# Will this change to a Trainium2 kernel pass its check?

The kernel runs 3 model parts in a row (sdxl, openelm, qwen317) on the 8 cores of one Trainium2 chip. It is written with Tile and Bass and kept as a source tree under src/, which a build step joins into one file. The check builds it, runs it in the instruction-level simulator with the race detector on, and compares the outputs with a reference. The source before the change passes.

## The change

~~~diff
--- /dev/null
+++ b/src/common/outputs.py
@@ -0,0 +1,20 @@
+from concourse import mybir
+from concourse.replica_groups import get_cc_xor_peer_info
+from src.common.exchange import ALL
+ARMS = 256
+def peer_of_arm(arm):
+    rank, node = arm.logical % 8, int(arm) // 128
+    return rank, rank and get_cc_xor_peer_info(arm.logical, rank, node_id_4=node)
+def to_rank_zero(k, name, dst, src):
+    with k.tc.collective(replica_groups=ALL, shared_outs=[dst[:]], sems=1, stream=name) as cc:
+        (recv,) = cc.sems
+        for arm in k.tc.SwitchCoreId([mybir.EngineType.Pool], n=ARMS):
+            rank, peer = peer_of_arm(arm)
+            if rank:
+                cc.remote_dma(dst[:, rank, :], src[:], remote_sem=recv, pid=peer.peer_pid, routing_id=peer.peer_routing_id,
+                              dma_engine_mask=peer.peer_dma_mask)
+            else:
+                cc.wait_entry_barrier(synchronizes=[])
+                engines = [get_cc_xor_peer_info(arm.logical + r, r, node_id_4=int(arm) // 128).peer_dma_mask.bit_count() for r in range(1, 8)]
+                cc.wait_inc(recv, sum(engines), acquire=[dst[:]])
+
--- a/src/main.py
+++ b/src/main.py
@@ -21,9 +21,9 @@
     for table in (consts.REGIONS, s_plan.REGIONS, e_plan.REGIONS, q_plan.REGIONS):
         t.place_all(table)
     stream = Stream(k, s_loads.loads(k) | e_loads.loads(k) | q_loads.loads(k))
-    stream.go("x", "qkv", "mem", "wo")
+    stream.go("x", "qkv", "mem", "wo", "wcq")
+    consts.make(k)
     setup.load(k, tables.small_loads(k))
-    consts.make(k)
     k.pool.memset(t["mixS"][:], 0.0)
     intake.run(k)
     consts.make_more(k)
@@ -31,9 +31,10 @@
     with section(k, "self") as s:
         attn.run(s, ln1.run(s))
     attn.exchange(k)
+    k.pool.memset(t["y0R"][:], 0.0)
     cross_kv.run(k)
     cross_kv.exchange(k)
-    stream.go("wcq", "wco", "gate", hold=["mixR", "ckR", "cvR"])
+    stream.go("wco", "gate", hold=["mixR", "ckR", "cvR"])
     rows.run(k)
     ffn.gather(k)
     stream.go("up", "down", "e_qkv", "e_wo", hold=["h3R"])
@@ -42,16 +43,18 @@
     hand_over.run(k)
     e_qkv.exchange(k)
     hand_over.copy_out(k)
-    stream.go("e_up", "e_down", hold=["kvR", "y0R"])
+    stream.go("e_up", "e_down", hold=["kvR"])
     e_attn.run(k)
     e_ffn.gather(k)
     stream.go("q_up", "q_down", hold=["e_hR"])
+    k.pool.memset(t["y1R"][:], 0.0)
     e_ffn.run(k)
     e_ffn.exchange(k)
     q_intake.run(k)
     q_ffn.gather(k)
+    k.pool.memset(t["y2R"][:], 0.0)
+    q_intake.copy_out(k)
     q_ffn.run(k)
     q_ffn.exchange(k)
-    q_intake.copy_out(k)
     q_ffn.finish(k)
 
--- a/src/openelm/hand_over.py
+++ b/src/openelm/hand_over.py
@@ -1,6 +1,6 @@
-from src.common.exchange import all_gather
 from src.common.kernel import Act
 from src.common.order import section
+from src.common.outputs import to_rank_zero
 from src.openelm import qkv
 from src.openelm.rows import intake
 from src.sdxl import ffn
@@ -19,10 +19,11 @@
         s.finished(s.pool, *(t[x] for x in ("e_q5", "e_tmp", "e_tab")))
 def copy_out(k):
     t = k.t
-    all_gather(k, [(t["y0R"][:], t["y0"][:])], "outputs")
+    to_rank_zero(k, "y0", t["y0R"], t["y0"])
     out = k.outs[0].rearrange("(h r u) (c f) -> c h u r f", h=2, r=8, c=2)
     for c in range(2):
         for h in range(2):
-            p0 = 64 * c + 32 * h
-            k.act.dma_start(out=out[c, h], in_=t["y0R"][p0:p0 + 32])
+            rows = slice(64 * c + 32 * h, 64 * c + 32 * h + 32)
+            k.act.dma_start(out=out[c, h, :, 1:8], in_=t["y0R"][rows, 1:8])
+            k.act.dma_start(out=out[c, h, :, 0], in_=t["y0"][rows])
 
--- a/src/openelm/plan.py
+++ b/src/openelm/plan.py
@@ -15,7 +15,7 @@
     ("kvR", 139776, [128, 3, 256], BF16, "e_kv", "e_attn"),
     ("e_hR", 146432, [128, 8, 384], BF16, "e_ag", "e_ffn"),
     ("e_rsR", 156672, [128, 8, 384], BF16, "e_rs", "q_in"),
-    ("y1R", 166912, [128, 8, 384], BF16, "q_ag", "q_sum"),
+    ("y1R", 166912, [128, 8, 384], BF16, "e_ffn", "q_sum"),
     ("ste", 132352, [128, 32], F32, "e_in", "q_in"),
     ("e_xn", 177152, [128, 384], BF16, "e_in", "e_attn"),
     ("e_hT", 178176, [128, 12, 32], BF16, "e_in", "e_in"),
--- a/src/qwen317/ffn.py
+++ b/src/qwen317/ffn.py
@@ -3,6 +3,7 @@
 from src.common.exchange import ALL, all_gather, send
 from src.common.kernel import Act, Alu
 from src.common.order import section
+from src.common.outputs import to_rank_zero
 def gains(s):
     t = s.k.t
     src = t["q_hR"][:].rearrange("p r (j q n) -> p j q r n", j=4, q=3)
@@ -84,8 +85,10 @@
         s.finished(pe, t["identf"], t["resid"], t["permQ"], t["q_rsR"])
         s.finished(act, t["y2"], k.pair[1])
         s.finished(dve, t["y2"], k.pair[1])
-    send(k, [(t["y2R"][32 * q:32 * q + 16], t["y2"][32 * q:32 * q + 16], "repeat", "R p f -> S p R f", {}) for q in range(4)], [t["y2R"][:]])
+    to_rank_zero(k, "y2", t["y2R"], t["y2"])
     out = k.outs[2].rearrange("(r v) (q f) -> q v r f", r=8, q=4)
     for q in range(4):
-        (k.sp, k.act)[q % 2].dma_start(out=out[q], in_=t["y2R"][32 * q:32 * q + 16])
+        rows = slice(32 * q, 32 * q + 16)
+        (k.act, k.sp)[q % 2].dma_start(out=out[q, :, 0], in_=t["y2"][rows])
+        (k.sp, k.act)[q % 2].dma_start(out=out[q, :, 1:8], in_=t["y2R"][rows, 1:8])
 
--- a/src/qwen317/intake.py
+++ b/src/qwen317/intake.py
@@ -1,5 +1,5 @@
-from src.common.exchange import all_gather
 from src.common.order import section
+from src.common.outputs import to_rank_zero
 from src.common.quarter import pick, rms_turn
 from src.openelm import ffn
 PIECES = [(0, 0, 0, 0, 384), (0, 384, 1, 0, 128), (1, 0, 1, 128, 256), (1, 256, 2, 0, 256),
@@ -26,10 +26,11 @@
         s.finished(dve, *(t[x] for x in ("q_xn", "ste", "resid")), *k.pair[0:3])
 def copy_out(k):
     t = k.t
-    all_gather(k, [(t["y1R"][:], t["y1"][:])], "outputs")
+    to_rank_zero(k, "y1", t["y1R"], t["y1"])
     out = k.outs[1].rearrange("(h r v) (q f) -> q h v r f", h=2, r=8, q=4)
     for q in range(4):
         for h in range(2):
-            p0 = 32 * q + 16 * h
-            k.act.dma_start(out=out[q, h], in_=t["y1R"][p0:p0 + 16])
+            rows = slice(32 * q + 16 * h, 32 * q + 16 * h + 16)
+            k.act.dma_start(out=out[q, h, :, 1:8], in_=t["y1R"][rows, 1:8])
+            k.act.dma_start(out=out[q, h, :, 0], in_=t["y1"][rows])
 
--- a/src/qwen317/plan.py
+++ b/src/qwen317/plan.py
@@ -6,7 +6,7 @@
     ("permQ", 211136, [128, 128], BF16, "setup", "q_sum"),
     ("q_hR", 152576, [128, 8, 192], BF16, "q_ag", "q_ffn"),
     ("q_rsR", 156672, [64, 8, 512], BF16, "q_rs", "q_sum"),
-    ("y2R", 166912, [128, 8, 512], BF16, "end", "end"),
+    ("y2R", 71680, [128, 8, 512], BF16, "q_in", "end"),
     ("q_xn", 177152, [128, 512], BF16, "q_in", "q_in"),
     ("q_hS", 178176, [128, 12, 16], BF16, "q_in", "q_ag"),
     ("q_hT", 179200, [128, 16, 128], BF16, "q_ffn", "q_ffn"),
--- a/src/sdxl/plan.py
+++ b/src/sdxl/plan.py
@@ -19,7 +19,7 @@
     ("cvR", 143872, [128, 8, 160], BF16, "s_ckv", "s_rows"),
     ("h3R", 146432, [128, 8, 640], BF16, "s_ag", "s_ffn"),
     ("rsR", 156672, [128, 8, 640], BF16, "s_rs", "e_in"),
-    ("y0R", 166912, [128, 8, 640], BF16, "e_kv", "q_in"),
+    ("y0R", 166912, [128, 8, 640], BF16, "s_ckv", "e_ag"),
     *((f"x{j}", 156672 + 2560 * j, [128, 1280], BF16, "setup", "s_self") for j in range(4)),
     *((f"xn{j}", 166912 + 2560 * j, [128, 1280], BF16, "s_self", "s_self") for j in range(4)),
     ("junk", 146432, [128, 1280], BF16, "s_self", "s_self"),
~~~

## Review

The diff reorders main.py, moves consts.make before setup.load, and places three new memsets and three calls of to_rank_zero. Starting from its main.py hunks: what order of phases does src/main.py hold, and which imports name the files that define them?

~~~text
$ cat -n src/main.py | sed -n '1,60p'
1	from src.common import consts, setup
2	from src.common.kernel import Kernel
3	from src.common.order import section
4	from src.common.stream import Stream
5	from src.openelm import attn as e_attn, ffn as e_ffn, hand_over, loads as e_loads, plan as e_plan, qkv as e_qkv, tables
6	from src.qwen317 import ffn as q_ffn, intake as q_intake, loads as q_loads, plan as q_plan
7	from src.sdxl import attn, cross_kv, ffn, intake, ln1, loads as s_loads, plan as s_plan, rows
8	STEPS = ["setup", "s_self", "s_ckv", "s_mix", "s_rows", "s_ag", "s_ffn", "s_rs", "e_in", "e_kv", "e_attn", "e_ag", "e_ffn", "e_rs",
9	         "q_in", "q_ag", "q_ffn", "q_rs", "q_sum", "end"]
10	ALL8, FOUR = ("core_a", "core_b", "hbm"), ("core_a", "core_b")
11	def input_shard_spec():
12	    spec = {n: (None, FOUR) for n in ("sdxl_w_q", "sdxl_w_k", "sdxl_w_v")}
13	    for n in ("sdxl_w_ck", "sdxl_w_cv", "sdxl_w_gate", "sdxl_w_up", "openelm_w_gate", "openelm_w_up", "qwen317_w_gate", "qwen317_w_up"):
14	        spec[n] = (None, ALL8)
15	    for n in ("sdxl_w_down", "openelm_w_down", "qwen317_w_down"):
16	        spec[n] = (ALL8, None)
17	    return spec | {"sdxl_b_gate": (ALL8,), "sdxl_b_up": (ALL8,)}
18	def tile_stack_sdxl_openelm_qwen317_kernel(tc, ins, outs):
19	    k = Kernel(tc, ins, outs, STEPS)
20	    t = k.t
21	    for table in (consts.REGIONS, s_plan.REGIONS, e_plan.REGIONS, q_plan.REGIONS):
22	        t.place_all(table)
23	    stream = Stream(k, s_loads.loads(k) | e_loads.loads(k) | q_loads.loads(k))
24	    stream.go("x", "qkv", "mem", "wo")
25	    setup.load(k, tables.small_loads(k))
26	    consts.make(k)
27	    k.pool.memset(t["mixS"][:], 0.0)
28	    intake.run(k)
29	    consts.make_more(k)
30	    tables.make(k)
31	    with section(k, "self") as s:
32	        attn.run(s, ln1.run(s))
33	    attn.exchange(k)
34	    cross_kv.run(k)
35	    cross_kv.exchange(k)
36	    stream.go("wcq", "wco", "gate", hold=["mixR", "ckR", "cvR"])
37	    rows.run(k)
38	    ffn.gather(k)
39	    stream.go("up", "down", "e_qkv", "e_wo", hold=["h3R"])
40	    ffn.run(k)
41	    ffn.exchange(k)
42	    hand_over.run(k)
43	    e_qkv.exchange(k)
44	    hand_over.copy_out(k)
45	    stream.go("e_up", "e_down", hold=["kvR", "y0R"])
46	    e_attn.run(k)
47	    e_ffn.gather(k)
48	    stream.go("q_up", "q_down", hold=["e_hR"])
49	    e_ffn.run(k)
50	    e_ffn.exchange(k)
51	    q_intake.run(k)
52	    q_ffn.gather(k)
53	    q_ffn.run(k)
54	    q_ffn.exchange(k)
55	    q_intake.copy_out(k)
56	    q_ffn.finish(k)
~~~

Lines 8-9 give the step order, and lines 18-56 the phase order; the imports name plan files for sdxl, openelm and qwen317. The diff moves y0R, y1R and y2R to new bytes or steps. Following those REGIONS tables: which tiles, at which offsets and steps, are placed in the whole of src/?

~~~text
$ grep -rnE '"[a-z_]+[0-9]*", "(end|setup|[seq]_[a-z]+)"\)|^ +\*?\(+f?"[^"]+", [0-9]+' src
src/sdxl/plan.py:3:    ("s_wq", 0, [128, 10, 320], BF16, "setup", "s_self"),
src/sdxl/plan.py:4:    ("s_wk", 6400, [128, 10, 320], BF16, "setup", "s_self"),
src/sdxl/plan.py:5:    ("s_wv", 12800, [128, 10, 320], BF16, "setup", "s_self"),
src/sdxl/plan.py:6:    ("s_wckv", 19200, [128, 2, 16, 160], BF16, "setup", "s_ckv"),
src/sdxl/plan.py:7:    ("s_wo", 29440, [128, 12, 1280], BF16, "setup", "s_rows"),
src/sdxl/plan.py:8:    ("s_wcq", 60160, [128, 10, 1280], BF16, "setup", "s_rows"),
src/sdxl/plan.py:9:    ("s_wco", 85760, [128, 10, 1280], BF16, "setup", "s_rows"),
src/sdxl/plan.py:10:    ("s_wg", 0, [128, 10, 640], BF16, "s_mix", "s_ffn"),
src/sdxl/plan.py:11:    ("s_wu", 12800, [128, 10, 640], BF16, "s_mix", "s_ffn"),
src/sdxl/plan.py:12:    ("s_wdn", 111360, [128, 5, 1280], BF16, "s_ag", "s_ffn"),
src/sdxl/plan.py:13:    ("permS", 130304, [128, 128], BF16, "setup", "e_in"),
src/sdxl/plan.py:14:    ("stl", 132352, [128, 20], F32, "s_rows", "s_rows"),
src/sdxl/plan.py:15:    ("resid", 133376, [128, 640], F32, "setup", "end"),
src/sdxl/plan.py:16:    ("bias3", 135936, [128, 3, 640], BF16, "setup", "s_rows"),
src/sdxl/plan.py:17:    ("mixR", 139776, [128, 3, 256], BF16, "s_ckv", "s_rows"),
src/sdxl/plan.py:18:    ("ckR", 141312, [128, 8, 160], BF16, "s_ckv", "s_rows"),
src/sdxl/plan.py:19:    ("cvR", 143872, [128, 8, 160], BF16, "s_ckv", "s_rows"),
src/sdxl/plan.py:20:    ("h3R", 146432, [128, 8, 640], BF16, "s_ag", "s_ffn"),
src/sdxl/plan.py:21:    ("rsR", 156672, [128, 8, 640], BF16, "s_rs", "e_in"),
src/sdxl/plan.py:22:    ("y0R", 166912, [128, 8, 640], BF16, "e_kv", "q_in"),
src/sdxl/plan.py:23:    *((f"x{j}", 156672 + 2560 * j, [128, 1280], BF16, "setup", "s_self") for j in range(4)),
src/sdxl/plan.py:24:    *((f"xn{j}", 166912 + 2560 * j, [128, 1280], BF16, "s_self", "s_self") for j in range(4)),
src/sdxl/plan.py:25:    ("junk", 146432, [128, 1280], BF16, "s_self", "s_self"),
src/sdxl/plan.py:26:    ("st1", 132608, [128, 64], F32, "s_self", "s_self"),
src/sdxl/plan.py:27:    ("st2", 132864, [128, 30], F32, "s_self", "s_self"),
src/sdxl/plan.py:28:    ("hT", 177152, [128, 10, 512], BF16, "s_self", "s_self"),
src/sdxl/plan.py:29:    ("qT", 187392, [128, 3, 256], BF16, "s_self", "s_self"),
src/sdxl/plan.py:30:    ("kT", 188928, [128, 3, 512], BF16, "s_self", "s_self"),
src/sdxl/plan.py:31:    ("v", 192000, [128, 4, 320], BF16, "s_self", "s_self"),
src/sdxl/plan.py:32:    ("P", 194560, [128, 4, 512], BF16, "s_self", "s_self"),
src/sdxl/plan.py:33:    ("PT", 198656, [128, 2, 4, 256], BF16, "s_self", "s_self"),
src/sdxl/plan.py:34:    ("mixS", 202752, [128, 8, 3, 32], BF16, "setup", "s_ckv"),
src/sdxl/plan.py:35:    ("xr", 204800, [128, 640], BF16, "setup", "s_ckv"),
src/sdxl/plan.py:36:    ("mem", 111360, [128, 2048], BF16, "setup", "s_ckv"),
src/sdxl/plan.py:37:    ("memT", 115456, [128, 16, 128], BF16, "s_ckv", "s_ckv"),
src/sdxl/plan.py:38:    ("ckvS", 146432, [128, 320], BF16, "s_ckv", "s_ckv"),
src/sdxl/plan.py:39:    ("ckT", 147456, [128, 10, 128], BF16, "s_rows", "s_rows"),
src/sdxl/plan.py:40:    ("c_xn", 150016, [128, 640], BF16, "s_rows", "s_rows"),
src/sdxl/plan.py:41:    ("h2T", 151296, [128, 10, 64], BF16, "s_rows", "s_rows"),
src/sdxl/plan.py:42:    ("cq", 152576, [128, 640], BF16, "s_rows", "s_rows"),
(112 lines in all)
~~~

The output stopped at src/sdxl/plan.py:42, so the list is incomplete. It put xn0-xn3 at 166912 to 177152 in s_self, the bytes where y0R now begins in s_ckv. Which sdxl tiles after line 42 lie there in s_ckv to e_ag?

~~~text
$ cat -n src/sdxl/plan.py | sed -n '42,80p'
42	    ("cq", 152576, [128, 640], BF16, "s_rows", "s_rows"),
43	    ("cqT", 153856, [128, 10, 64], BF16, "s_rows", "s_rows"),
44	    ("cmT", 155136, [128, 10, 64], BF16, "s_rows", "s_rows"),
45	    ("cP", 194560, [128, 10, 128], BF16, "s_rows", "s_rows"),
46	    ("cPT", 197120, [128, 10, 128], BF16, "s_rows", "s_rows"),
47	    ("stc", 132864, [128, 32], F32, "s_rows", "s_rows"),
48	    ("f_xn", 177152, [128, 640], BF16, "s_rows", "s_rows"),
49	    ("h3S", 178432, [128, 10, 64], BF16, "s_rows", "s_ag"),
50	    ("hid", 187392, [128, 5, 512], BF16, "s_ffn", "s_ffn"),
51	    ("gel", 192512, [128, 2, 512], BF16, "s_ffn", "s_ffn"),
52	    *((f"rsS{m}", 194560 + 2560 * m, [128, 1280], BF16, "s_ffn", "s_rs") for m in range(4)),
53	    ("y0", 204800, [128, 640], BF16, "e_in", "e_kv"),
54	]
~~~

The diff ends y0R at e_ag and starts y1R at e_ffn in src/openelm/plan.py. Which openelm tiles lie at 166912 to 177152 or 71680 to 79872, and in which steps?

~~~text
$ cat -n src/openelm/plan.py | sed -n '1,60p'
1	from src.common.arena import F32, BF16
2	REGIONS = [
3	    ("e_wqkv", 25600, [128, 12, 1152], BF16, "s_ag", "e_in"),
4	    ("e_wo", 53248, [128, 6, 1536], BF16, "s_ag", "e_attn"),
5	    ("e_wg", 71680, [128, 12, 448], BF16, "e_kv", "e_ffn"),
6	    ("e_wu", 82432, [128, 12, 448], BF16, "e_kv", "e_ffn"),
7	    ("e_wdn", 93184, [112, 4, 1536], BF16, "e_kv", "e_ffn"),
8	    ("e_tab", 207360, [96, 4, 5, 32], F32, "s_ckv", "e_in"),
9	    ("e_mask", 209920, [128, 256], BF16, "s_ckv", "e_attn"),
10	    ("permE", 210432, [128, 128], BF16, "setup", "q_in"),
11	    ("e_cs", 210688, [96, 2, 32], BF16, "setup", "s_ckv"),
12	    ("e_g", 210816, [96, 2, 64], BF16, "setup", "s_ckv"),
13	    ("e_iq", 211072, [128, 1], F32, "setup", "s_ckv"),
14	    ("e_ik", 201728, [128, 256], F32, "s_ckv", "s_ckv"),
15	    ("kvR", 139776, [128, 3, 256], BF16, "e_kv", "e_attn"),
16	    ("e_hR", 146432, [128, 8, 384], BF16, "e_ag", "e_ffn"),
17	    ("e_rsR", 156672, [128, 8, 384], BF16, "e_rs", "q_in"),
18	    ("y1R", 166912, [128, 8, 384], BF16, "q_ag", "q_sum"),
19	    ("ste", 132352, [128, 32], F32, "e_in", "q_in"),
20	    ("e_xn", 177152, [128, 384], BF16, "e_in", "e_attn"),
21	    ("e_hT", 178176, [128, 12, 32], BF16, "e_in", "e_in"),
22	    ("e_q5", 179200, [96, 5, 64], F32, "e_in", "e_in"),
23	    ("e_tmp", 180480, [96, 4, 5, 32], F32, "e_in", "e_in"),
24	    ("e_rot", 183040, [96, 6, 64], BF16, "e_in", "e_in"),
25	    ("e_kvS", 183808, [128, 96], BF16, "e_in", "e_kv"),
26	    ("e_qT", 184064, [64, 3, 128], BF16, "e_in", "e_attn"),
27	    ("e_v", 184832, [128, 3, 2, 64], BF16, "e_attn", "e_attn"),
28	    ("e_P", 185600, [128, 3, 256], BF16, "e_attn", "e_attn"),
29	    ("e_sq", 187392, [96, 5, 64], F32, "e_in", "e_in"),
30	    ("e_PT", 187392, [128, 3, 2, 128], BF16, "e_attn", "e_attn"),
31	    ("e_mT", 188928, [128, 6, 32], BF16, "e_attn", "e_attn"),
32	    ("e_hS", 189440, [128, 12, 32], BF16, "e_attn", "e_ag"),
33	    ("e_hid", 190208, [112, 4, 256], BF16, "e_ffn", "e_ffn"),
34	    ("e_sil", 192512, [112, 2, 256], BF16, "e_ffn", "e_ffn"),
35	    *((f"e_rsS{m}", 194560 + 3072 * m, [128, 1536], BF16, "e_ffn", "e_rs") for m in range(2)),
36	    ("y1", 200704, [128, 384], BF16, "q_in", "q_ag"),
37	]
~~~

src/openelm/plan.py:5-7 puts e_wg, e_wu and e_wdn over 71680 and up until e_ffn, and y2R moves to 71680 in q_in. The sdxl tail gives y0 at 204800 until e_kv. Which qwen317 tiles share 71680 to 79872, 166912 to 173056, or y1 at 200704?

~~~text
$ cat -n src/qwen317/plan.py | sed -n '1,40p'
1	from src.common.arena import F32, BF16
2	REGIONS = [
3	    ("q_wg", 0, [128, 16, 768], BF16, "e_ag", "q_ffn"),
4	    ("q_wu", 24576, [128, 16, 768], BF16, "e_ag", "q_ffn"),
5	    ("q_wdn", 105472, [128, 6, 2048], BF16, "e_ag", "q_ffn"),
6	    ("permQ", 211136, [128, 128], BF16, "setup", "q_sum"),
7	    ("q_hR", 152576, [128, 8, 192], BF16, "q_ag", "q_ffn"),
8	    ("q_rsR", 156672, [64, 8, 512], BF16, "q_rs", "q_sum"),
9	    ("y2R", 166912, [128, 8, 512], BF16, "end", "end"),
10	    ("q_xn", 177152, [128, 512], BF16, "q_in", "q_in"),
11	    ("q_hS", 178176, [128, 12, 16], BF16, "q_in", "q_ag"),
12	    ("q_hT", 179200, [128, 16, 128], BF16, "q_ffn", "q_ffn"),
13	    ("q_sil", 183296, [128, 2, 384], BF16, "q_ffn", "q_ffn"),
14	    ("q_hn", 184832, [128, 768], BF16, "q_ffn", "q_ffn"),
15	    ("q_hid", 187392, [128, 6, 128], BF16, "q_ffn", "q_ffn"),
16	    *((f"q_rsS{n}", 194560 + 1024 * n, [128, 512], BF16, "q_ffn", "q_rs") for n in range(4)),
17	    ("y2", 201728, [128, 512], BF16, "q_sum", "end"),
18	]
~~~

The new src/common/outputs.py imports ALL from src/common/exchange.py, and the diff replaces two calls of all_gather and one of send with to_rank_zero. How do those helpers order the entry barrier, the senders and the receive semaphore that to_rank_zero now handles itself?

~~~text
$ cat -n src/common/exchange.py | sed -n '1,60p'
1	ALL = [list(range(8))]
2	def send(k, sends, acquire, stream=None):
3	    with k.tc.collective(replica_groups=ALL, shared_outs=acquire, sems=1, stream=stream) as cc:
4	        (recv,) = cc.sems
5	        inc = 0
6	        for dst, src, kind, pattern, sizes in sends:
7	            inc += cc.remote_dma_broadcast_einops(dst, src, remote_sem=recv, sizes=sizes or None, **{kind: pattern})
8	        cc.wait_inc(recv, inc, acquire=acquire)
9	def all_gather(k, pairs, stream=None):
10	    send(k, [(dst, src, "repeat", "R p f -> S p R f", {}) for dst, src in pairs], [dst for dst, _ in pairs], stream)
11	def scatter_sums(k, dst, tiles, parts):
12	    rows = 16 * parts
13	    sends = [(dst[rows * m:rows * m + rows].rearrange_multi_partition("(c t) r f -> c t r f", c=parts), src[:], "rearrange",
14	              "R (S t) (c f) -> S c t R f", dict(c=parts)) for m, src in enumerate(tiles)]
15	    send(k, sends, [dst[:]])
~~~

to_rank_zero in the diff calls wait_entry_barrier, wait_inc, remote_dma and SwitchCoreId. Where are these defined in lib/?

~~~text
$ grep -rnE 'def (wait_entry_barrier|wait_inc|remote_dma|SwitchCoreId|collective|get_cc_xor_peer_info|remote_dma_broadcast)|class .*Collective' lib/concourse
(library or docs, not printed)
~~~

src/qwen317/plan.py puts no weight tile on 71680 to 79872, and src/common/exchange.py:3-8 makes each core send and wait without a barrier call. The lib grep pointed to lib/concourse/tile.py lines 1108 and 1200. Does remote_dma wait for the entry barrier on the sender itself?

~~~text
$ cat -n lib/concourse/tile.py | sed -n '1108,1187p'
(library or docs, not printed)
~~~

lib/concourse/tile.py:1136 takes remote_dma's barrier wait from a helper whose name says once; synchronizes=[] lay outside those lines. to_rank_zero opens 256 switch arms: those of nonzero rank send, those of rank 0 wait. Where is that once-state held, and is it reset for each arm?

~~~text
$ grep -rnE '_entry_barrier_wait_once|_barrier_waited|entry_barrier_wait|_waited_arms|synchronizes' lib/concourse/tile.py
(library or docs, not printed)
~~~

The grep does not show a reset; it pointed to the helper at lib/concourse/tile.py:1416. Does the helper hold its state per switch arm or once over the whole collective?

~~~text
$ cat -n lib/concourse/tile.py | sed -n '1400,1470p'
(library or docs, not printed)
~~~

The helper holds its state per basic block (tile.py:1419-1424), so if each arm is its own block, as is likely, the remote_dma in each sending arm waits for the entry barrier. The diff also moves consts.make before setup.load. Does consts.make read or write any tile that setup.load would have to fill first?

~~~text
$ cat -n src/common/consts.py | sed -n '1,60p'
1	from src.common.arena import F32, BF16
2	from src.common.kernel import Alu
3	GROUPS = ((("sdxl_g_a", 10), ("sdxl_b_a", 10)),
4	          (("sdxl_g_c", 10), ("sdxl_b_c", 10), ("sdxl_g_m", 10), ("sdxl_b_m", 10), ("sdxl_b_gate", 5), ("sdxl_b_up", 5),
5	           ("openelm_g_a", 12), ("openelm_g_m", 12), ("qwen317_g_m", 16)))
6	VECTORS, ROWS = {}, [0, 0]
7	for _g, _names in enumerate(GROUPS):
8	    for _name, _n in _names:
9	        VECTORS[_name] = (_g, ROWS[_g], _n)
10	        ROWS[_g] += _n
11	REGIONS = [
12	    ("ident", 130048, [128, 128], BF16, "setup", "end"),
13	    ("pair2", 130560, [128, 128], F32, "setup", "end"),
14	    ("pair4", 131072, [128, 128], F32, "setup", "end"),
15	    ("vecs0", 131584, [128, 20], F32, "s_self", "s_self"),
16	    ("vecs1", 131680, [128, 90], F32, "s_rows", "end"),
17	    ("vstage0", 132096, [128, 128], BF16, "setup", "s_self"),
18	    ("vstage1", 206720, [128, 128], BF16, "setup", "s_rows"),
19	    ("epsc", 211904, [128, 2], F32, "setup", "end"),
20	    ("identf", 211968, [128, 128], F32, "setup", "end"),
21	]
22	def make(k):
23	    t, pool = k.t, k.pool
24	    identf = t["identf"]
25	    k.eps = {}
26	    for i, e in enumerate((1e-5, 1e-6)):
27	        k.eps[e] = t["epsc"][:, i:i + 1]
28	        pool.memset(k.eps[e], e)
29	    pool.memset(identf[:, :], 1.0)
30	    pool.affine_select(out=identf[:, :], in_=identf[:, :], pattern=[[-1, 128]], compare_op=Alu.is_equal, fill=0.0, base=0, channel_multiplier=1)
31	    pool.tensor_copy(t["ident"][:, :], identf[:, :])
32	def make_more(k):
33	    t, pool = k.t, k.pool
34	    identf, pair2, pair4 = t["identf"], t["pair2"], t["pair4"]
35	    pool.tensor_tensor(out=pair2[:, 0:64], in0=identf[:, 0:64], in1=identf[:, 64:128], op=Alu.add)
36	    pool.tensor_tensor(out=pair4[:, 0:32], in0=pair2[:, 0:32], in1=pair2[:, 32:64], op=Alu.add)
37	    pool.tensor_scalar(out=pair2[:, 0:64], in0=pair2[:, 0:64], scalar1=0.5, scalar2=None, op0=Alu.mult)
38	    pool.tensor_copy(pair2[:, 64:128], pair2[:, 0:64])
39	    for q in range(1, 4):
40	        pool.tensor_copy(pair4[:, 32 * q:32 * q + 32], pair4[:, 0:32])
41	    pool.tensor_copy(t["permS"][:, :].rearrange("p (c m t) -> p c m t", c=2, m=4), identf[:, :].rearrange("p (m c t) -> p c m t", m=4, c=2))
42	    pool.tensor_copy(t["permE"][:, :].rearrange("p (q m t) -> p q m t", q=4, m=2), identf[:, :].rearrange("p (m q t) -> p q m t", m=2, q=4))
43	    pool.memset(t["permQ"][:, :], 0.0)
44	    pool.tensor_copy(t["permQ"][:, :].rearrange("p (q m t) -> p q m t", q=4, m=2)[:, :, 0], identf[:, 0:64].rearrange("p (q t) -> p q t", q=4))
45	def small_loads(k, group):
46	    out, stage = [], k.t[f"vstage{group}"]
47	    for name, (g, row, n) in VECTORS.items():
48	        if g != group:
49	            continue
50	        src = k.ins[name].rearrange("(k p) -> k p", p=128)
51	        if name.startswith("openelm"):
52	            src = k.ins[name].rearrange("(q j p) -> j q p", p=128, j=3)
53	        out.append((stage, stage[row:row + n, :], src))
54	    return out
55	def turn_vectors(s, group, bank):
56	    t, n = s.k.t, ROWS[group]
57	    ps = bank.bitcast(BF16)
58	    m = s.pe.did(s.pe.eng.transpose(ps[:, 0:n], t[f"vstage{group}"][0:n, :], t["ident"][0:n, 0:n]))
59	    def copy():
60	        s.dve.wait(s.pe, m)
~~~

src/common/consts.py:22-31 touches identf, ident and epsc, and no staged load, so the early consts.make opens no read. Another hazard remains: the old send took partitions 32q to 32q+16 of y2, but to_rank_zero sends src[:]. Does the finish in src/qwen317/ffn.py write all 128 partitions of y2?

~~~text
$ cat -n src/qwen317/ffn.py | sed -n '48,91p'
48	            pe.wait(dve, hid[i // 3])
49	            inst = pe.eng.matmul(ps, t["q_hid"][:, i, :], t["q_wdn"][:, i, 512 * n:512 * n + 512], start=i == 0, stop=i == 5)
50	        c = pe.did(inst)
51	        lane, out = (dve, act)[n % 2], t[f"q_rsS{n}"]
52	        lane.wait(pe, c)
53	        s.ready(lane, lane.did(lane.eng.tensor_copy(out[:], ps) if lane is dve else lane.eng.copy(out[:], ps)), out)
54	def gather(k):
55	    t = k.t
56	    all_gather(k, [(t["q_hR"][:], t["q_hS"][:].rearrange("p a n -> p (a n)"))])
57	def run(k):
58	    t = k.t
59	    with section(k, "qwen_ffn") as s:
60	        s.act.eng.preload_act_table(Act.Silu)
61	        down(s, up(s, gains(s)))
62	        s.finished(s.pe, t["q_hT"], t["q_wg"], t["q_wu"], t["q_hn"], t["q_hid"], t["q_wdn"], t["ident"])
63	        s.finished(s.act, t["q_hR"], t["q_hT"], t["vecs1"], t["q_sil"], *k.pair)
64	        s.finished(s.dve, t["q_hR"], t["q_hT"], t["vecs1"], t["q_sil"], t["q_hn"], t["q_hid"], *k.pair)
65	def exchange(k):
66	    t = k.t
67	    rows = lambda n: t["q_rsR"][16 * n:16 * n + 16]
68	    send(k, [(rows(n), t[f"q_rsS{n}"][:], "rearrange", "R (S t) f -> S t R f", {}) for n in range(4)], [t["q_rsR"][:]])
69	def finish(k):
70	    t = k.t
71	    with section(k, "qwen_sum") as s:
72	        pe, act, dve = s.pe, s.act, s.dve
73	        p, counts = k.pair[1], []
74	        for b in range(2):
75	            pe.eng.matmul(p[:, b, 0:256], t["identf"][:, :], t["resid"][:, 256 * b:256 * b + 256], start=True, stop=False)
76	        for b in range(2):
77	            for r in range(8):
78	                inst = pe.eng.matmul(p[:, b, 0:256], t["permQ"][0:64, :], t["q_rsR"][:, r, 256 * b:256 * b + 256], start=False, stop=r == 7)
79	            counts.append(pe.did(inst))
80	        act.wait(pe, counts[0])
81	        act.did(act.eng.copy(t["y2"][:, 0:256], p[:, 0, 0:256]))
82	        dve.wait(pe, counts[1])
83	        dve.did(dve.eng.tensor_copy(t["y2"][:, 256:512], p[:, 1, 0:256]))
84	        s.finished(pe, t["identf"], t["resid"], t["permQ"], t["q_rsR"])
85	        s.finished(act, t["y2"], k.pair[1])
86	        s.finished(dve, t["y2"], k.pair[1])
87	    send(k, [(t["y2R"][32 * q:32 * q + 16], t["y2"][32 * q:32 * q + 16], "repeat", "R p f -> S p R f", {}) for q in range(4)], [t["y2R"][:]])
88	    out = k.outs[2].rearrange("(r v) (q f) -> q v r f", r=8, q=4)
89	    for q in range(4):
90	        (k.sp, k.act)[q % 2].dma_start(out=out[q], in_=t["y2R"][32 * q:32 * q + 16])
~~~

src/qwen317/ffn.py:75-83 write y2 on all 128 partitions, so sending src[:] reads no unwritten row. The lines read leave open whether outputs of cores other than worker 1 are compared, how streams y0, y1 and y2 share semaphores, and how to_rank_zero's count is raised. Does the check pass with these open?

## Verdict

1. The change sends y0, y1 and y2 to rank 0 alone. src/common/exchange.py:2-8 had each core broadcast and wait.
2. Early sender: tile.py:1136 attaches the entry wait to remote_dma, and tile.py:1419-1424 keep that state per basic block. Each arm therefore waits. Closed if the arms are separate blocks, which is likely.
3. Memory: y0R (166912 to 177152) follows xn0-xn3, which end in s_self (sdxl/plan.py:24), and ends in e_ag. y1R begins there in e_ffn. y2R, 71680 to 79872, follows e_wg, which ends in e_ffn (openelm/plan.py:5). q_wu ends at 49152 and q_wdn starts at 105472 (qwen317/plan.py:4-5). Closed.
4. Unwritten slots: other ranks read y0R, y1R and y2R slots that no peer fills. The three new memsets write them first, and slot 0 comes from the local tile. y2 is written on all 128 partitions (qwen317/ffn.py:75-83). Closed.
5. consts.make before setup.load reads no loaded tile (consts.py:22-31). s_wcq is placed from setup (sdxl/plan.py:8). Closed.
6. Count: the waiter sums the set bits of the engine masks from peer info of the same logical core and XOR as each sender. One increment per engine is likely; open.
7. The risk that weighs most is open: ranks 1 to 7 now write zeros to most output rows. The design likely relies on outputs taken from rank 0. Separate streams are open too, likely harmless. The likely result is a pass.

Forecast: passes.

## The check

~~~text
tile_stack_sdxl_openelm_qwen317.py: 34 modules, 1394 lines
Relative error of output 0 in the simulator: 5.079e-03
Relative error of output 1 in the simulator: 6.381e-03
Relative error of output 2 in the simulator: 7.505e-03
1 passed
~~~

## What the pass rests on

The check passed with relative errors 5.079e-03, 6.381e-03 and 7.505e-03, so the open points did no harm in this run; it does not show why. On ranks 1 to 7 no peer fills y2R, yet those cores copy it out. Does the pass rest on the memset of y2R?

The memset of y2R in src/main.py is the write that gives slots 1 to 7 contents on ranks 1 to 7, since to_rank_zero sends to rank 0 alone. The output DMAs in src/qwen317/ffn.py read those slots on each core. y2R starts at 71680, where e_wg lay until e_ffn. Without the memset the cores other than worker 1 should read bytes last written through e_wg, and the check should report a bad read there.

~~~diff
--- a/src/main.py
+++ b/src/main.py
@@ -52,7 +52,6 @@
     e_ffn.exchange(k)
     q_intake.run(k)
     q_ffn.gather(k)
-    k.pool.memset(t["y2R"][:], 0.0)
     q_intake.copy_out(k)
     q_ffn.run(k)
     q_ffn.exchange(k)
~~~

Bad read: workers among 2 to 8 should stop at an output DMA that reads y2R at 71680, with a message of potentially conflicting with e_wg or of uninitialized bytes.

~~~text
tile_stack_sdxl_openelm_qwen317.py: 34 modules, 1393 lines
E   concourse.bass_interp.WorkerFailure: Worker process crashed during simulation: 2 (exit code 1), 3 (exit code 1), 4 (exit code 1), 5 (exit code 1), 6 (exit code 1), 7 (exit code 1), 8 (exit code 1)
E   Worker 2 raised RuntimeError: Attempt to read data for sbuf tensor timed_kernel/y2R_211 (id: 117) accessed memory that's potentially conflicting with
E     - timed_kernel/e_wg_172 (debug: Some(OpDebugInfo(OpDebugInfoData { op_name: None, tensorizer_id: None, filename: Some("tile_stack_sdxl_openelm_qwen317.py"), lineno: Some(25), bass_funcname: Some("common_arena__Arena.place"), kernel_name: Some("test_tile_stack_sdxl_openelm_qwen317:timed_kernel"), 
E    [len(self.mem_ids) = 128]
E   caused by RuntimeError: in instruction I-3147: OpDebugInfo(OpDebugInfoData { op_name: None, tensorizer_id: None, filename: Some("tile_stack_sdxl_openelm_qwen317.py"), lineno: Some(818), bass_funcname: Some("qwen317_ffn__finish"), kernel_name: Some("test_tile_stack_sdxl_openelm_qwen317:timed_kernel"), 
E   (The other workers' errors are in this exception's `raised`, and on stderr.)
1 failed
~~~

## Why

In the changed kernel, to_rank_zero in src/common/outputs.py sends y2 to slots 1 to 7 of y2R on rank 0 alone, yet the output DMAs in src/qwen317/ffn.py read those slots on each core. On the other ranks the memset of y2R in src/main.py is what writes them. Without that line, workers 2 to 8 crashed, and worker 2 was reported reading y2R where bytes potentially conflict with e_wg, placed at 71680 until e_ffn. The runs do not isolate the memsets of y0R and y1R, the entry barrier, the summed count or the separate streams. The kernel passed where each core's copied-out slots of y2R had been written through y2R, by sends or by a memset, and failed where cores that received no sends had no memset either.

Read before the verdict: src/main.py:1-60, src/sdxl/plan.py:42-80, src/openelm/plan.py:1-60, src/qwen317/plan.py:1-40, src/common/exchange.py:1-60, lib/concourse/tile.py:1108-1187, lib/concourse/tile.py:1400-1470, src/common/consts.py:1-60, src/qwen317/ffn.py:48-91.
